# Will this change to a Trainium2 kernel pass its check?

The kernel runs 3 model parts in a row (ditl, mixerb, mamba370) on the 8 cores of one Trainium2 chip. It is written with Tile and Bass and kept as a source tree under src/, which a build step joins into one file. The check builds it, runs it in the instruction-level simulator with the race detector on, and compares the outputs with a reference. The source before the change passes.

## The change

~~~diff
--- a/src/schedule.py
+++ b/src/schedule.py
@@ -189,9 +189,10 @@
     scan.mix(ctx, 0)
     scan.weigh(ctx, 2)
     scan.weigh(ctx, 3)
+    warm.fill(ctx, 2)
     scan.mix(ctx, 1)
     mamba_proj.gate_silu(ctx, z)
-    warm.fill(ctx, 3)
+    warm.fill(ctx, 4)
     scan.finish(ctx, 0)
     scan.finish(ctx, 1)
     ditl_out.store(ctx)
~~~

## Review

The diff adds warm.fill(ctx, 2) between scan.weigh(ctx, 3) and scan.mix(ctx, 1) and raises a later fill from 3 to 4. Where is warm defined, and which lines of src/ call fill or touch names of warm?

~~~text
$ grep -rnE warm src
src/ditl/norm_mid.py:1:from src.common import norm, warm
src/ditl/norm_mid.py:9:    warm.fill(ctx, 3)
src/schedule.py:2:from src.common import arena, consts, fold, vectors, warm
src/schedule.py:46:    warm.fill(ctx, 20)
src/schedule.py:67:    warm.fill(ctx, 3)
src/schedule.py:91:    warm.fill(ctx, 10)
src/schedule.py:92:    begun = warm.fill(ctx, 1, sb("d.h2G1")[:, 0].rearrange("p k t -> p (k t)"))
src/schedule.py:132:            warm.fill(ctx, 5, h[:])
src/schedule.py:133:        begun = warm.fill(ctx, 1, hG[:, 0, 0])
src/schedule.py:145:            warm.fill(ctx, 4)
src/schedule.py:154:            warm.fill(ctx, 6, sb("m.part11")[:])
src/schedule.py:170:    warm.fill(ctx, 7, sb("s.nT")[:].rearrange("p k t -> p (k t)"))
src/schedule.py:194:    warm.fill(ctx, 3)
src/common/warm.py:3:    bank, ones = ctx.bank(BANK, name="warm"), ctx.sb("c.ones")
~~~

The grep placed the name warm in src/common/warm.py line 3, with a bank named "warm" and c.ones, and the calls of fill in src/schedule.py and src/ditl/norm_mid.py. What does fill issue, on which engine, into which bank, and does it take or wait on a semaphore?

~~~text
$ cat -n src/common/warm.py | sed -n '1,40p'
1	BANK = 7
2	def fill(ctx, count, after=None, cols=512):
3	    bank, ones = ctx.bank(BANK, name="warm"), ctx.sb("c.ones")
4	    for i in range(count):
5	        rhs = ones[:, 0:cols] if after is None or i else after
6	        inst = ctx.nc.tensor.matmul(bank[:, 0 : rhs.shape[1]], ctx.sb("c.ident")[:], rhs, start=True, stop=True)
7	    return inst
~~~

Lines 1 to 7 of src/common/warm.py show tensor.matmul from c.ident and c.ones into bank 7, with no semaphore named in fill. The hazard opened is a live tile in bank 7 at the new call. What does src/schedule.py around the hunk place before and after it, and does any line there name a bank?

~~~text
$ cat -n src/schedule.py | sed -n '136,202p'
136	        token.down(ctx, n, banks)
137	        channel.normalize(ctx, n, banks)
138	        if n == 0:
139	            mixer_loads.down(ctx, 1, begun)
140	            mamba_loads.weights(ctx)
141	            mamba_loads.out(ctx)
142	            down.down(ctx, LOW, ((0, 0), (0, 1)), (2, 3))
143	        else:
144	            low = ditl_out.total(ctx, LOW, 0)
145	            warm.fill(ctx, 4)
146	        channel.up(ctx, n)
147	        channel.quarter(ctx, n, banks)
148	        if n:
149	            ditl_out.finish(ctx, LOW, low)
150	            ditl_out.send(ctx)
151	        channel.down(ctx, n)
152	        if n:
153	            nc.scalar.preload_act_table_set("natural_log_exp_and_others")
154	            warm.fill(ctx, 6, sb("m.part11")[:])
155	        else:
156	            down.down(ctx, LOW, ((1, 0),), (2,))
157	            mamba_prep.skip(ctx, 6)
158	        x = channel.fold(ctx, n)
159	        if n == 0:
160	            xb = sb("m.xb")
161	            nc.scalar.copy(xb[:], x[:, 0:384])
162	    return x
163	def mamba(ctx, x):
164	    nc, sb, ex = ctx.nc, ctx.sb, ctx.exchange
165	    mamba_norm.normalize(ctx, x)
166	    mamba_norm.send(ctx)
167	    channel.fold_rows(ctx, 1, 2)
168	    ex.open({"y1": [sb("m.y1G")], "part0": [sb("s.partG0")], "part1": [sb("s.partG1")], "y2": [sb("s.y2G")]})
169	    mixer_out.send(ctx)
170	    warm.fill(ctx, 7, sb("s.nT")[:].rearrange("p k t -> p (k t)"))
171	    steps.start(ctx)
172	    nc.scalar.preload_act_table(ACT.Exp)
173	    mamba_proj.features(ctx, KEY)
174	    steps.run(ctx)
175	    mamba_proj.features(ctx, VAL)
176	    key = mamba_proj.conv(ctx, KEY)
177	    val = mamba_proj.conv(ctx, VAL)
178	    mamba_proj.silu(ctx, KEY, key)
179	    exponents = scan.exponents(ctx)
180	    mamba_proj.silu(ctx, VAL, val)
181	    steps.columns(ctx)
182	    scan.link(ctx)
183	    scan.scaled_values(ctx)
184	    for h in range(4):
185	        scan.fade(ctx, h, exponents)
186	    z = mamba_proj.gates(ctx)
187	    scan.weigh(ctx, 0)
188	    scan.weigh(ctx, 1)
189	    scan.mix(ctx, 0)
190	    scan.weigh(ctx, 2)
191	    scan.weigh(ctx, 3)
192	    scan.mix(ctx, 1)
193	    mamba_proj.gate_silu(ctx, z)
194	    warm.fill(ctx, 3)
195	    scan.finish(ctx, 0)
196	    scan.finish(ctx, 1)
197	    ditl_out.store(ctx)
198	    mixer_out.store(ctx)
199	    mamba_out.partial(ctx)
200	    mamba_out.finish(ctx)
201	    mamba_out.send(ctx)
202	    mamba_out.store(ctx)
~~~

Line 186 of src/schedule.py makes z by mamba_proj.gates and line 193 uses it in gate_silu; the old fill at 194 came after that use, the new one falls between them. Hazard one: z lies in the bank of warm. Lines 168 to 202 name no bank. Which bank does gates take? The file src/mamba370/proj.py is inferred from the module name.

~~~text
$ cat -n src/mamba370/proj.py | sed -n '1,60p'
1	from src.common.types import ACT, F32, OP, P
2	from src.mamba370.config import GATE
3	VAL, KEY = 0, 2
4	U_BANKS, CONV_BANKS, Z_BANK = {KEY: 1, VAL: 2}, {KEY: 3, VAL: 4}, 7
5	def moving(ctx, k):
6	    return ctx.sb("s.nG")[:, :, k, :].rearrange("p r (a i) -> p a r i", a=2)
7	def multiply(ctx, out, weights):
8	    for k in range(6):
9	        ctx.nc.tensor.matmul(out, weights[:, k], moving(ctx, k), start=k == 0, stop=k == 5)
10	def pair(ctx, bank, at):
11	    b = ctx.bank(bank, (P, 2, 256), F32, "pair")
12	    for i in range(2):
13	        multiply(ctx, b[:, i], ctx.sb("s.w")[:, :, at + 128 * i : at + 128 * i + 128])
14	    return b
15	def features(ctx, f):
16	    ctx.nc.vector.tensor_copy(ctx.sb("s.u")[:, f : f + 2, 4:260], pair(ctx, U_BANKS[f], 128 * f)[:])
17	def conv(ctx, f):
18	    nc, bank = ctx.nc, ctx.bank(CONV_BANKS[f], (P, 2, 256), F32, "conv")
19	    for i in range(2):
20	        for j in range(4):
21	            nc.tensor.matmul(bank[:, i], ctx.sb("s.diag")[:, 4 * (f + i) + j], ctx.sb("s.u")[:, f + i, 1 + j : 257 + j], start=j == 0, stop=j == 3)
22	    nc.scalar.activation(ctx.sb("s.th")[:, f : f + 2], bank[:], ACT.Tanh)
23	    return bank
24	def silu(ctx, f, bank):
25	    ctx.nc.vector.scalar_tensor_tensor(ctx.sb("s.uT")[:, f : f + 2], ctx.sb("s.th")[:, f : f + 2], 1.0, bank[:], OP.add, OP.mult)
26	def gates(ctx):
27	    return pair(ctx, Z_BANK, GATE)
28	def gate_silu(ctx, bank):
29	    th = ctx.sb("s.th")[:, 4:6]
30	    ctx.nc.scalar.activation(th, bank[:], ACT.Tanh, scale=0.5)
31	    ctx.nc.vector.scalar_tensor_tensor(ctx.sb("s.gate")[:], th, 1.0, bank[:], OP.add, OP.mult)
~~~

Z_BANK is 7 at line 4 of src/mamba370/proj.py, the bank of warm, and gate_silu reads z at lines 30 and 31 after the new fill in program order. So hazard one is real sharing. How is ctx.bank defined: does a second call on bank 7 make a new tile, and what then happens to readers of the old?

~~~text
$ grep -rnE 'def bank|def sb|tile_pool|\.tile\(|psum|PSUM|tile_release|\.release\(' src
src/schedule.py:16:        sbuf, psum = arena.open_pools(stack, tc)
src/schedule.py:19:        ctx = Ctx(tc, ins, outs, arena.Arena(sbuf, psum, regions, STAGES))
src/common/arena.py:1:from src.common.types import F32, P, PSUM, size_of
src/common/arena.py:30:    def __init__(self, sbuf, psum, regions, stages):
src/common/arena.py:31:        self.sbuf, self.psum = sbuf, psum
src/common/arena.py:39:            self.tiles[name] = self.sbuf.tile(r.shape, r.dtype, name=name.replace(".", "_"), tag=name, offset=r.offset)
src/common/arena.py:41:    def bank(self, index, shape=(P, 512), dtype=F32, name="bank"):
src/common/arena.py:44:        return self.psum.tile(list(shape), dtype, name=tag, tag=tag, offset=index * BANK)
src/common/arena.py:46:    sbuf = stack.enter_context(tc.tile_pool(name="arena", bufs=1))
src/common/arena.py:47:    psum = stack.enter_context(tc.tile_pool(name="banks", bufs=1, space=PSUM))
src/common/arena.py:48:    return sbuf, psum
src/common/types.py:8:PSUM = bass.MemoryType.PSUM
src/common/context.py:8:    def sb(self, name):
src/common/context.py:10:    def bank(self, *args, **kwargs):
~~~

Lines 41 to 47 of src/common/arena.py make each bank a psum.tile with name and tag and a fixed offset index * BANK, in a pool with bufs=1; whether the tags of z and warm differ was not shown. What is the tag, and are stages or offsets of SBUF tiles such as c.ones ruled here too?

~~~text
$ cat -n src/common/arena.py | sed -n '1,48p'
1	from src.common.types import F32, P, PSUM, size_of
2	LIMIT = 207 * 1024
3	BANK = 2048
4	class Region:
5	    def __init__(self, name, shape, dtype, first, last):
6	        self.name, self.shape, self.dtype, self.first, self.last = name, list(shape), dtype, first, last
7	        n = size_of(dtype)
8	        for d in shape[1:]:
9	            n *= d
10	        self.bytes = (n + 63) // 64 * 64
11	        self.offset = None
12	def pack(regions, stages):
13	    index = {s: i for i, s in enumerate(stages)}
14	    placed, top = [], 0
15	    for r in sorted(regions, key=lambda r: -r.bytes):
16	        a, b = index[r.first], index[r.last]
17	        assert a <= b, r.name
18	        busy = sorted((q.offset, q.offset + q.bytes) for q in placed if index[q.first] <= b and a <= index[q.last])
19	        at = 0
20	        for lo, hi in busy:
21	            if at + r.bytes <= lo:
22	                break
23	            at = max(at, hi)
24	        r.offset = at
25	        placed.append(r)
26	        top = max(top, at + r.bytes)
27	    assert top <= LIMIT, f"the plan needs {top} bytes of SBUF"
28	    return top
29	class Arena:
30	    def __init__(self, sbuf, psum, regions, stages):
31	        self.sbuf, self.psum = sbuf, psum
32	        self.used = pack(regions, stages)
33	        self.regions = {r.name: r for r in regions}
34	        assert len(self.regions) == len(regions), "two regions with one name"
35	        self.tiles, self.count = {}, 0
36	    def __getitem__(self, name):
37	        if name not in self.tiles:
38	            r = self.regions[name]
39	            self.tiles[name] = self.sbuf.tile(r.shape, r.dtype, name=name.replace(".", "_"), tag=name, offset=r.offset)
40	        return self.tiles[name]
41	    def bank(self, index, shape=(P, 512), dtype=F32, name="bank"):
42	        self.count += 1
43	        tag = f"{name}{self.count}"
44	        return self.psum.tile(list(shape), dtype, name=tag, tag=tag, offset=index * BANK)
45	def open_pools(stack, tc):
46	    sbuf = stack.enter_context(tc.tile_pool(name="arena", bufs=1))
47	    psum = stack.enter_context(tc.tile_pool(name="banks", bufs=1, space=PSUM))
48	    return sbuf, psum
~~~

Lines 42 to 44 of src/common/arena.py give each bank a fresh tag from a count and the same byte offset, so z and warm are separate tiles at 7 * 2048. What Tile does with a new tile at an offset held by a live one decides between a wait, a refusal and silent sharing. Where does lib/ treat the offset of a tile?

~~~text
$ grep -rnE 'offset: *(int|Optional)|overlap|def tile\(|released|deadlock' lib/concourse
(library or docs, not printed)
~~~

The grep in lib/ pointed to lib/concourse/tile_rust.pyi line 111 for tile and lib/concourse/tile_scheduler.py lines 95 to 224 for the deadlock dump, but did not show how an overlapping offset is treated. Do the pages in docs/ say what a tile placed over a live one waits on, and whether a late access to the old one is refused?

~~~text
$ grep -rnE 'offset=|same (bytes|offset|memory|slot)|overlapp|slot.*(free|wait|releas)|releas.*(last|slot|tile)|deadlock' docs
(library or docs, not printed)
~~~

The grep pointed to docs/trainium-docs/programming-models/02-tile.md, lines 48 to 65 on offsets and line 206 on order: a tile placed with offset= holds back its first write until tiles written before it on the same bytes are no longer used; in a manual_schedule region, the compile ends in a deadlock error when the slot that an instruction has to have is freed only by work written further down its own engine. What follows for an old tile used after the new one is written?

~~~text
$ cat -n docs/trainium-docs/programming-models/02-tile.md | sed -n '46,66p'
(library or docs, not printed)
~~~

Line 48 of 02-tile.md says that a tile placed with offset= holds back its first write until the last use of tiles written before it on the same bytes, so bank 7 sharing gives a wait of the new fill on gate_silu, not an overwrite. Hazard two: a cycle through the matmuls behind that fill. Where is scan.mix, and is the order manual?

~~~text
$ grep -rnE 'def (mix|weigh|finish|exponents|link|fade|scaled_values)\(|manual_schedule|tile_critical|priority|TileContext' src
src/ditl/qkv.py:17:    def finish(self):
src/ditl/out.py:19:def finish(ctx, half, b):
src/schedule.py:20:        stack.enter_context(tc.manual_schedule(engines={ENG.PE, ENG.Activation, ENG.DVE, ENG.Pool, ENG.SP}))
src/common/stream.py:16:        with self.tc.tile_critical(name=f"burst{self.turn}", done=done) as section:
src/common/pipeline.py:17:        with self.tc.tile_critical(name=name, done=done):
src/mamba370/scan.py:3:def exponents(ctx):
src/mamba370/scan.py:14:def fade(ctx, h, banks):
src/mamba370/scan.py:17:def link(ctx):
src/mamba370/scan.py:24:def scaled_values(ctx):
src/mamba370/scan.py:32:def weigh(ctx, h):
src/mamba370/scan.py:35:def mix(ctx, f):
src/mamba370/scan.py:45:def finish(ctx, f):
src/mamba370/out.py:32:def finish(ctx):
~~~

Line 20 of src/schedule.py sets tc.manual_schedule for PE, Activation, DVE, Pool and SP, and scan.mix stands at line 35 of src/mamba370/scan.py. Does mix(1) hold PE work behind the new fill whose result Activation or DVE must take before gate_silu, and do weigh and mix use bank 7?

~~~text
$ cat -n src/mamba370/scan.py | sed -n '1,60p'
1	from src.common.types import ACT, BF16, F32, OP, P
2	RUN_BANKS, LINK_BANK, V_BANK, MIX_BANKS = (0, 5, 6, 1), 3, 4, (2, 3)
3	def exponents(ctx):
4	    nc, sb = ctx.nc, ctx.sb
5	    run, neg, minus = sb("s.runT"), sb("s.neg"), sb("s.minus")
6	    banks = [ctx.bank(b, (P, 384), F32, "runb") for b in RUN_BANKS]
7	    for at, src, masked in ((slice(0, 256), slice(0, 256), slice(0, 128)), (slice(256, 384), slice(128, 256), slice(256, 384))):
8	        for h, bank in enumerate(banks):
9	            row = slice(32 * h, 32 * h + 1)
10	            nc.tensor.matmul(bank[:, at], minus[row, :], run[row, src], start=True, stop=False)
11	        for bank in banks:
12	            nc.tensor.matmul(bank[:, masked], sb("c.ident")[:], neg[:], start=False, stop=True)
13	    return banks
14	def fade(ctx, h, banks):
15	    for a, at in ((0, slice(0, 256)), (1, slice(256, 384))):
16	        ctx.nc.scalar.activation(ctx.sb("s.fade")[:, h, at], banks[h][:, at], ACT.Exp, bias=ctx.sb("s.col")[:, a, 4 + h : 5 + h])
17	def link(ctx):
18	    nc, sb = ctx.nc, ctx.sb
19	    put, get = sb("s.uT")[:, 2], sb("s.uT")[:, 3]
20	    bank = ctx.bank(LINK_BANK, (P, 384), F32, "link")
21	    nc.tensor.matmul(bank[:, 0:256], put[:, 0:128], get, start=True, stop=True)
22	    nc.tensor.matmul(bank[:, 256:384], put[:, 128:256], get[:, 128:256], start=True, stop=True)
23	    nc.vector.tensor_copy(sb("s.link")[:], bank[:])
24	def scaled_values(ctx):
25	    nc, sb = ctx.nc, ctx.sb
26	    bank = ctx.bank(V_BANK, (P, 2, 256), BF16, "vT")
27	    for a in range(2):
28	        for f in range(2):
29	            nc.tensor.transpose(bank[:, a, 128 * f : 128 * f + 128], sb("s.uT")[:, f, 128 * a : 128 * a + 128], sb("c.ident")[:])
30	    split = lambda ap: ap.rearrange("p t (h e) -> p t h e", e=64)
31	    nc.vector.tensor_tensor(split(sb("s.vd")[:]), split(bank[:]), sb("s.col")[:, :, 0:4].unsqueeze(3).to_broadcast([P, 2, 4, 64]), OP.mult)
32	def weigh(ctx, h):
33	    fade = ctx.sb("s.fade")[:, h]
34	    ctx.nc.vector.tensor_tensor(fade, fade, ctx.sb("s.link")[:], OP.mult)
35	def mix(ctx, f):
36	    nc, sb = ctx.nc, ctx.sb
37	    fades, vd = sb("s.fade"), sb("s.vd")
38	    bank = ctx.bank(MIX_BANKS[f], (P, 256), F32, "mix")
39	    for q in range(2):
40	        h, e = 2 * f + q, slice(64 * q, 64 * q + 64)
41	        src = slice(64 * h, 64 * h + 64)
42	        nc.tensor.matmul(bank[e, :], vd[:, 0, src], fades[:, h, 0:256], start=True, stop=False)
43	        nc.tensor.matmul(bank[e, 128:256], vd[:, 1, src], fades[:, h, 256:384], start=False, stop=True)
44	    nc.vector.scalar_tensor_tensor(sb("s.mix")[:, f], sb("s.uT")[:, f], sb("s.skip")[:, f : f + 1], bank[:], OP.mult, OP.add)
45	def finish(ctx, f):
46	    nc, sb = ctx.nc, ctx.sb
47	    nc.vector.scalar_tensor_tensor(sb("s.gm")[:, f], sb("s.gate")[:, f], 0.5, sb("s.mix")[:, f], OP.mult, OP.mult)
48	    nc.scalar.activation(sb("s.gm2")[:, f], sb("s.gm")[:, f], ACT.Square)
~~~

Lines 42 to 44 of src/mamba370/scan.py show mix(1) has matmuls and then a vector instruction reading their bank, ahead of line 31 of src/mamba370/proj.py on vector. Its bank, 3 by MIX_BANKS in line 2, leaves bank 7 alone. Does the written order bind each engine under manual_schedule, so that the cycle cannot be undone by reordering? Line 206 of 02-tile.md was pointed to earlier.

~~~text
$ cat -n docs/trainium-docs/programming-models/02-tile.md | sed -n '194,210p'
(library or docs, not printed)
~~~

Lines 202 to 208 of 02-tile.md show that, inside the region, the written order holds for each listed engine and that a waiting instruction holds up what is written after it on its own engine, so the cycle cannot likely be reordered away. The cycle crosses two engines, where line 206 speaks of one. Does the changed kernel stop on this cycle of waits?

## Verdict

1. The change puts two warm matmuls between scan.weigh(3) and scan.mix(1), src/schedule.py 191-192, and raises the fill at 194 from 3 to 4.
2. Shared bytes: warm.py line 1 uses bank 7; proj.py line 4 gives z bank 7. arena.py 42-44 makes each bank a separate tile at index * BANK. By line 48 of 02-tile.md a tile placed with offset= holds back its first write until the last use of tiles written before it on the same bytes. An overwrite of z is therefore closed by that wait.
3. Before, the last uses of z, proj.py lines 30 and 31, stood ahead of the fill at 194, so its wait could be met.
4. Now the fill stands before them. On tensor, mix(1)'s matmuls, scan.py 42-43, stand behind the fill. On vector, mix(1)'s scalar_tensor_tensor, line 44, needs those matmuls and stands ahead of proj.py line 31, which the fill waits for. schedule.py line 20 fixes PE and DVE order.
5. The cycle is fill, proj.py 31, scan.py 44, scan.py 42-43, fill. It weighs most, and nothing read breaks it; the build likely refuses it as a deadlock.
6. Mix banks 2 and 3 do not meet bank 7. The lifetime of c.ones and c.ident here was not read and stays open, though the old fill at 194 reads them later. The raised count at 194 follows z's last use in program order and adds no earlier wait.

Forecast: deadlock.

## The check

~~~text
tile_stack_ditl_mixerb_mamba370.py: 44 modules, 1400 lines
E   concourse.bass_interp.DeadlockException: Deadlock detected!
E   Tile warm128_1775 (needed by I-1776, InstMatmult from src/common/warm.py:6) is waiting for a slot of tag 'warm128' (without tag= or offset=, a tile's tag is its name) of pool 'banks' (bufs=1); live tiles on the bytes of that tag's free slots: pair126_1751.
E   If tiles on the same bytes must be live at the same time, give one of them other bytes, for example with offset= or a larger ring window.
Core 0 deadlocked waiting for tile slot warm128_1775 (space=PSUM, bytes=262144, tag=Some("warm128_banks_98")) in I-1776
(cores stuck: [0]; every core's waits and its program are in check.log)
1 failed
~~~

## Finding the cause

The build refused the kernel: warm128_1775 waits for its slot while pair126_1751 lives on those bytes, as the cycle predicted. One possible try is another bank for the fill between the two mixes. Which calls of bank exist in src/, and does a tile made from line 179 to 192 of src/schedule.py share a bank of RUN_BANKS?

~~~text
$ grep -rnE '\.bank\(|BANKS? *=|BANKS?, ' src
src/ditl/down.py:13:    banks = [ctx.bank(b, name="down") for b in banks]
src/ditl/proj.py:4:    b, rows = ctx.bank(bank, name="own"), sb("d.rows")[:].rearrange("t (b j n) -> t j b n", j=2, n=128)
src/ditl/proj.py:14:        bank, b = ctx.bank(1 + c, name="o"), slice(2 * c, 2 * c + 2)
src/ditl/norm_in.py:33:    bank = ctx.bank(3 + k % 4, (P, 512), BF16, "xT")
src/ditl/mod.py:9:    b = ctx.bank(bank, name="modp")
src/ditl/mod.py:25:    b = ctx.bank(bank, (P, 2, 8), F32, "modc")
src/ditl/mod.py:34:    b = ctx.bank(bank, name="modr")
src/ditl/mod.py:44:        b, at = ctx.bank(bank, name="modr"), slice(512 * c, 512 * c + 512)
src/ditl/norm_mid.py:11:    banks = [ctx.bank(4 + half, (P, 2, P), BF16, "n2T") for half in range(2)]
src/ditl/up.py:15:    ctx.pipeline.run(f"ff_up{half}{tiles[0]}", steps, [ctx.bank(b, name="up") for b in banks], [h2, wup, vec], [(hid, len(steps))])
src/ditl/scores.py:2:S_BANKS = ((3, 4, 5, 6), (0, 1, 2, 3))
src/ditl/scores.py:3:T_BANKS = ((4, 5, 6, 0), (1, 2, 3, 4))
src/ditl/scores.py:7:        bank = ctx.bank(S_BANKS[h][m], name="s")
src/ditl/scores.py:15:        bank = ctx.bank(T_BANKS[h][n], name="sT")
src/ditl/attend.py:4:    av, recip = ctx.bank(5 + h, (P, 4, 65), F32, "av"), sb("d.recip")[:, h]
src/ditl/attend.py:12:    bank = ctx.bank(0, (P, 4, P), BF16, "mixT")
src/ditl/qkv.py:5:        self.q, self.k, self.v = ctx.bank(0, name="q"), ctx.bank(1, name="k"), ctx.bank(2, (P, 4, P), F32, "v")
src/ditl/out.py:10:    b = ctx.bank(bank, name="ff")
src/mixerb/channel.py:4:HT_BANK, UP_BANKS, DOWN_BANKS, FOLD_BANK = 4, (1, 2, 3), (4, 2), 1
src/mixerb/channel.py:16:    bank = ctx.bank(HT_BANK, (P, 6, P), BF16, "hT")
src/mixerb/channel.py:29:    banks = [ctx.bank(b, (P, P), name="up") for b in UP_BANKS]
src/mixerb/channel.py:47:    banks = [ctx.bank(b, name="dn") for b in DOWN_BANKS]
src/mixerb/channel.py:54:    bank = ctx.bank(FOLD_BANK, name="xx")
src/mixerb/channel.py:59:    out, cols = ctx.bank(bank, name="xr"), ctx.sb(f"m.partG{n}")[:].rearrange("p j (b n) -> p b j n", n=128)
src/mixerb/token.py:4:U_BANKS, X_BANKS = (0, 1, 2, 3, 4), (5, 6)
src/mixerb/token.py:14:    banks = [ctx.bank(b, name="tu") for b in U_BANKS]
src/mixerb/token.py:18:    banks = [ctx.bank(b, name="x") for b in X_BANKS]
src/mixerb/prep.py:17:    b = ctx.bank(bank, (P, 6), F32, "bup")
src/common/norm.py:8:    both = ctx.bank(bank, (P, 4), F32, "join")
src/common/warm.py:1:BANK = 7
src/common/warm.py:3:    bank, ones = ctx.bank(BANK, name="warm"), ctx.sb("c.ones")
src/common/arena.py:3:BANK = 2048
src/common/vectors.py:8:    b = ctx.bank(bank, (P, n), BF16, "vec")
src/common/context.py:11:        return self.arena.bank(*args, **kwargs)
src/mamba370/proj.py:4:U_BANKS, CONV_BANKS, Z_BANK = {KEY: 1, VAL: 2}, {KEY: 3, VAL: 4}, 7
src/mamba370/proj.py:11:    b = ctx.bank(bank, (P, 2, 256), F32, "pair")
src/mamba370/proj.py:18:    nc, bank = ctx.nc, ctx.bank(CONV_BANKS[f], (P, 2, 256), F32, "conv")
src/mamba370/proj.py:27:    return pair(ctx, Z_BANK, GATE)
src/mamba370/norm_in.py:11:    total = ctx.bank(3, (P, 1), F32, "ms")
src/mamba370/norm_in.py:16:    turned = ctx.bank(4, (P, 3, P), BF16, "nT")
(53 lines in all)
~~~

The build output named the waiting tile warm128_1775 and the live tile pair126_1751, but of the instructions held back only I-1776 at src/common/warm.py:6. Which lines of check.log name these two tiles, and do they show the vector instruction of mix(1) or gate_silu waiting?

~~~text
$ grep -rnE 'warm128|pair126|mix129|scan.py|proj.py' check.log
3:Core 0, ins I-1779, InstMatmult from src/mamba370/scan.py:42 deadlocked waiting for instruction I-1777, InstMatmult from src/common/warm.py:6 to start in instruction I-1779
4:Core 0, ins I-1780, InstMatmult from src/mamba370/scan.py:43 deadlocked waiting for instruction I-1779, InstMatmult from src/mamba370/scan.py:42 to start in instruction I-1780
5:Core 0, ins I-1781, InstMatmult from src/mamba370/scan.py:42 deadlocked waiting for instruction I-1779, InstMatmult from src/mamba370/scan.py:42 to start in instruction I-1781
6:Core 0, ins I-1781, InstMatmult from src/mamba370/scan.py:42 deadlocked waiting for instruction I-1780, InstMatmult from src/mamba370/scan.py:43 to start in instruction I-1781
7:Core 0, ins I-1782, InstMatmult from src/mamba370/scan.py:43 deadlocked waiting for instruction I-1779, InstMatmult from src/mamba370/scan.py:42 to start in instruction I-1782
8:Core 0, ins I-1782, InstMatmult from src/mamba370/scan.py:43 deadlocked waiting for instruction I-1781, InstMatmult from src/mamba370/scan.py:42 to start in instruction I-1782
9:Core 0, ins I-1782, InstMatmult from src/mamba370/scan.py:43 deadlocked waiting for instruction I-1780, InstMatmult from src/mamba370/scan.py:43 to start in instruction I-1782
10:Core 0, ins I-1783, InstTensorScalarPtr from src/mamba370/scan.py:44 deadlocked waiting for instruction I-1782, InstMatmult from src/mamba370/scan.py:43 to complete in instruction I-1783
11:Core 0, ins I-1783, InstTensorScalarPtr from src/mamba370/scan.py:44 deadlocked waiting for instruction I-1779, InstMatmult from src/mamba370/scan.py:42 to complete in instruction I-1783
12:Core 0, ins I-1783, InstTensorScalarPtr from src/mamba370/scan.py:44 deadlocked waiting for instruction I-1780, InstMatmult from src/mamba370/scan.py:43 to complete in instruction I-1783
13:Core 0, ins I-1783, InstTensorScalarPtr from src/mamba370/scan.py:44 deadlocked waiting for instruction I-1781, InstMatmult from src/mamba370/scan.py:42 to complete in instruction I-1783
14:Core 0, ins I-1786, InstTensorScalarPtr from src/mamba370/proj.py:31 deadlocked waiting for instruction I-1783, InstTensorScalarPtr from src/mamba370/scan.py:44 to start in instruction I-1786
16:Core 0, ins I-1788, InstMatmult from src/common/warm.py:6 deadlocked waiting for instruction I-1782, InstMatmult from src/mamba370/scan.py:43 to start in instruction I-1788
20:Core 0, ins I-1793, InstTensorScalarPtr from src/mamba370/scan.py:47 deadlocked waiting for instruction I-1786, InstTensorScalarPtr from src/mamba370/proj.py:31 to complete in instruction I-1793
21:Core 0, ins I-1795, InstActivation from src/mamba370/scan.py:48 deadlocked waiting for instruction I-1793, InstTensorScalarPtr from src/mamba370/scan.py:47 to complete in instruction I-1795
22:Core 0, ins I-1796, InstTensorScalarPtr from src/mamba370/scan.py:47 deadlocked waiting for instruction I-1786, InstTensorScalarPtr from src/mamba370/proj.py:31 to complete in instruction I-1796
[cut]
~~~

Log lines 3, 10 and 14 give three waits of the cycle, which the slot wait in the build output closes: scan.py 42 behind warm.py 6, scan.py 44 behind scan.py 43, proj.py 31 behind scan.py 44. The bank list was cut at 40 of 53 lines; the printed ones hold none of src/mamba370/scan.py, where RUN_BANKS stands. Which banks do the mamba370 files take, and is any tile there on bank 0 between exponents and mix(1)?

~~~text
$ grep -rnE 'bank\(|BANKS?\b.*=|bank=' src/mamba370
src/mamba370/proj.py:4:U_BANKS, CONV_BANKS, Z_BANK = {KEY: 1, VAL: 2}, {KEY: 3, VAL: 4}, 7
src/mamba370/proj.py:11:    b = ctx.bank(bank, (P, 2, 256), F32, "pair")
src/mamba370/proj.py:18:    nc, bank = ctx.nc, ctx.bank(CONV_BANKS[f], (P, 2, 256), F32, "conv")
src/mamba370/norm_in.py:11:    total = ctx.bank(3, (P, 1), F32, "ms")
src/mamba370/norm_in.py:16:    turned = ctx.bank(4, (P, 3, P), BF16, "nT")
src/mamba370/steps.py:3:DT_BANK, COL_BANK = 0, 2
src/mamba370/steps.py:7:    bank = ctx.bank(DT_BANK, (P, 256), F32, "dt")
src/mamba370/steps.py:21:    bank = ctx.bank(COL_BANK, (P, 2, 8), F32, "col")
src/mamba370/scan.py:2:RUN_BANKS, LINK_BANK, V_BANK, MIX_BANKS = (0, 5, 6, 1), 3, 4, (2, 3)
src/mamba370/scan.py:6:    banks = [ctx.bank(b, (P, 384), F32, "runb") for b in RUN_BANKS]
src/mamba370/scan.py:20:    bank = ctx.bank(LINK_BANK, (P, 384), F32, "link")
src/mamba370/scan.py:26:    bank = ctx.bank(V_BANK, (P, 2, 256), BF16, "vT")
src/mamba370/scan.py:38:    bank = ctx.bank(MIX_BANKS[f], (P, 256), F32, "mix")
src/mamba370/out.py:4:SS_BANK, OUT_BANKS, Y_BANK, SS2_BANK = 1, (4, 5, 6, 0), 2, 3
src/mamba370/out.py:12:            bank, at = ctx.bank(OUT_BANKS[2 * a + c], name="o"), AT[a] + 512 * c
src/mamba370/out.py:26:    part, ss = sb("s.part"), ctx.bank(SS_BANK, (P, 2), F32, "ss")
src/mamba370/out.py:35:    bank, ss = ctx.bank(Y_BANK, name="y2"), ctx.bank(SS2_BANK, (P, 2), F32, "ss2")
src/mamba370/prep.py:33:    b = ctx.bank(bank, (P, 2), F32, "skip")
~~~

The grep showed bank 0 in mamba370 in steps.py line 3, RUN_BANKS and OUT_BANKS; none of link, vT, gates, mix(0) or mix(1) lies there, and src/schedule.py 185-192 calls fade, gates, weigh and mix. After fade(0) bank 0 is therefore free until out.py line 12. Does the kernel build and match the reference when the early fill takes bank 0?

The message names warm128_1775, which waits for its slot while pair126_1751 is live on the same bytes. pair126 is z, made by mamba_proj.gates in bank 7 (proj.py lines 4 and 27), and fill also takes bank 7 (warm.py line 1). z has its last use in gate_silu, proj.py line 31. check.log line 14 holds that instruction behind scan.py line 44 on vector, lines 10 to 13 hold scan.py 44 for the matmuls at scan.py 42-43, and line 3 holds the first of those behind a matmul of the new fill. The fill waits for z's release, which closes the cycle. The added warm.fill(ctx, 2) before scan.mix(ctx, 1) set it off. The raised count of 4 plays no part.

~~~diff
--- a/src/common/warm.py
+++ b/src/common/warm.py
@@ -1,6 +1,6 @@
 BANK = 7
-def fill(ctx, count, after=None, cols=512):
-    bank, ones = ctx.bank(BANK, name="warm"), ctx.sb("c.ones")
+def fill(ctx, count, after=None, cols=512, bank=BANK):
+    bank, ones = ctx.bank(bank, name="warm"), ctx.sb("c.ones")
     for i in range(count):
         rhs = ones[:, 0:cols] if after is None or i else after
         inst = ctx.nc.tensor.matmul(bank[:, 0 : rhs.shape[1]], ctx.sb("c.ident")[:], rhs, start=True, stop=True)
--- a/src/schedule.py
+++ b/src/schedule.py
@@ -189,7 +189,7 @@
     scan.mix(ctx, 0)
     scan.weigh(ctx, 2)
     scan.weigh(ctx, 3)
-    warm.fill(ctx, 2)
+    warm.fill(ctx, 2, bank=0)
     scan.mix(ctx, 1)
     mamba_proj.gate_silu(ctx, z)
     warm.fill(ctx, 4)
~~~

The check likely passes. The early fill waits on bank 0 for the activations of fade(0), which mix(0) already needs, and no longer for z. The later fill of 4 in bank 7 follows the last use of z, and the output tile in bank 0 comes after the fill on tensor.

~~~text
tile_stack_ditl_mixerb_mamba370.py: 44 modules, 1400 lines
Relative error of output 0 in the simulator: 2.566e-03
Relative error of output 1 in the simulator: 4.796e-03
Relative error of output 2 in the simulator: 6.541e-03
1 passed
~~~

The fix was run again with one part left out at a time (lines of the changed kernel):
- src/common/warm.py:2: needed; without it: E   TypeError: common_warm__fill() got an unexpected keyword argument 'bank'
- src/schedule.py:192: needed; without it: E   concourse.bass_interp.DeadlockException: Deadlock detected!

## Why

The added warm.fill(ctx, 2) in src/schedule.py made warm128_1775 in bank 7 (src/common/warm.py line 1) while z, pair126_1751, was live there (src/mamba370/proj.py line 4), and its first matmul waited for that slot. Per check.log, the first matmul of mix(1), scan.py 42, waited behind the fill; the vector instruction at scan.py 44 waited for mix(1)'s matmuls; and proj.py 31, which reads z, waited behind scan.py 44. That closed the cycle, and the build stopped. With this fill in bank 0 the check passed, the later count still 4; without bank=0 in the call it deadlocked again.

In these runs, a fill in z's bank written between gates and mix(1) deadlocked, while the kernel held where the first fill in that bank after gates was written after gate_silu.

Read before the verdict: src/common/warm.py:1-40, src/schedule.py:136-202, src/mamba370/proj.py:1-60, src/common/arena.py:1-48, docs/trainium-docs/programming-models/02-tile.md:46-66, src/mamba370/scan.py:1-60, docs/trainium-docs/programming-models/02-tile.md:194-210.
